# Will this change to a Trainium2 kernel pass its check?

The kernel runs 3 model parts in a row (unet, rnnt, qwen05) on the 8 cores of one Trainium2 chip. It is written with Tile and Bass and kept as a source tree under src/, which a build step joins into one file. The check builds it, runs it in the instruction-level simulator with the race detector on, and compares the outputs with a reference. The source before the change passes.

## The change

~~~diff
--- a/src/common/batch.py
+++ b/src/common/batch.py
@@ -1,6 +1,8 @@
-def batch(k, name, tile, dmas, engines):
+from src.common.order import queued
+def batch(k, name, tile, dmas, engines, after=None):
     sem = k.tc.alloc_semaphore(name)
     with k.tc.tile_critical(name=name, done={(sem, 16 * len(dmas)): [tile]}):
+        queued(k, k.tc.active_crit_inst, after)
         for n, (dst, src) in enumerate(dmas):
             engines[n % len(engines)].dma_start(out=dst, in_=src).then_inc(sem, 16)
     return tile
--- a/src/common/stream.py
+++ b/src/common/stream.py
@@ -9,34 +9,38 @@
 FIRST += [(f"qwen_{n}{l}", wide(128, 7)) for l in range(2) for n in "kv"]
 SECOND = [(f"qwen_{n}{l}", wide(c, t)) for l in range(2) for n, c, t in (("q", 896, 7), ("o", 896, 7), ("gate", 608, 7), ("up", 608, 7), ("down", 896, 5))]
 PLACES = lay(*RING, FIRST) | lay(*RING, SECOND)
+class Load:
+    def __init__(self, name, tiles, n, pieces):
+        self.name, self.tiles, self.n, self.pieces = name, tiles, n, pieces
+def matrix(name, w, blocks=1):
+    (rows, n), pieces = w.shape, []
+    full, rest = divmod(rows, P)
+    src = w[: full * P, :].rearrange("(t p) n -> p t n", p=P)
+    for b in range(blocks):
+        cols = slice(b * n // blocks, (b + 1) * n // blocks)
+        pieces.append(((slice(0, P), slice(0, full), cols), src[:, :, cols]))
+    if rest:
+        pieces.append(((slice(0, rest), slice(full, full + 1), slice(0, n)), w[full * P :, :].rearrange("(t p) n -> p t n", t=1)))
+    return Load(name, full + (rest > 0), n, pieces)
 class Stream:
-    def __init__(self, k):
+    def __init__(self, k, loads, windows):
         self.k, self.tiles, self.count = k, {}, 0
+        self.loads, self.windows = {load.name: load for load in loads}, dict(windows)
         self.sems = [k.tc.alloc_semaphore(f"stream_{n}") for n in range(SEMS)]
-        self.gate = None
-    def load(self, name, tiles, n, pieces):
-        for _ in self.steps(name, tiles, n, pieces):
-            pass
-    def steps(self, name, tiles, n, pieces):
-        k, tc = self.k, self.k.tc
-        w = self.tiles[name] = k.sb("w_" + name, [P, tiles, n], BF16, at=PLACES[name])
-        for at, (rows, mid, src) in enumerate(pieces):
-            sem = self.sems[self.count % SEMS]
-            self.count += 1
-            with tc.tile_critical(name=f"load_{name}{at}", done={(sem, 16): [w]}):
-                behind(k, tc.active_crit_inst, self.gate)
-                k.nc.sync.dma_start(out=w[rows, mid, :], in_=src).then_inc(sem, 16)
-            yield w
-    def parts(self, name, w, parts=1):
-        full, rest = divmod(w.shape[0], P)
-        src, step = w[: full * P, :].rearrange("(t p) n -> p t n", p=P), -(-full // parts)
-        pieces = [(slice(0, P), slice(a, min(a + step, full)), src[:, a : min(a + step, full), :]) for a in range(0, full, step)]
-        if rest:
-            pieces.append((slice(0, rest), slice(full, full + 1), w[full * P :, :].rearrange("(t p) n -> p t n", t=1)))
-        return self.steps(name, full + (rest > 0), w.shape[1], pieces)
-    def matrix(self, name, w):
-        for _ in self.parts(name, w):
-            pass
+    def window(self, name, gate=None):
+        for item in self.windows.pop(name, "").split():
+            load, _, piece = item.partition("/")
+            for n in [int(piece)] if piece else range(len(self.loads[load].pieces)):
+                self._send(self.loads[load], n, gate)
+    def _send(self, load, n, gate):
+        k, tc, (index, src) = self.k, self.k.tc, load.pieces[n]
+        if load.name not in self.tiles:
+            self.tiles[load.name] = k.sb("w_" + load.name, [P, load.tiles, load.n], BF16, at=PLACES[load.name])
+        w, sem = self.tiles[load.name], self.sems[self.count % SEMS]
+        self.count += 1
+        with tc.tile_critical(name=f"load_{load.name}_{n}", done={(sem, 16): [w]}):
+            behind(k, tc.active_crit_inst, gate)
+            k.nc.sync.dma_start(out=w[index], in_=src).then_inc(sem, 16)
     def __getitem__(self, name):
         return self.tiles[name]
 
--- a/src/common/vectors.py
+++ b/src/common/vectors.py
@@ -2,7 +2,7 @@
 from src.common.shapes import BF16, F32, P
 def rows_of(v):
     return v.rearrange("(t p) -> t p", p=P)
-def load_rows(k, name, rows, engines):
+def load_rows(k, name, rows, engines, after=None):
     total = sum(ap.shape[0] for _, ap in rows)
     stage, at, where, dmas = k.sb(name + "_rows", [total, P], BF16), 0, {}, []
     for key, ap in rows:
@@ -13,7 +13,7 @@
         dmas.append((dst, ap))
         where[key] = (at, n)
         at += n
-    return batch(k, name + "_rows", stage, dmas, engines), where
+    return batch(k, name + "_rows", stage, dmas, engines, after), where
 def columns(k, name, loaded, bank):
     stage, where = loaded
     total = stage.shape[0]
--- a/src/qwen/attention.py
+++ b/src/qwen/attention.py
@@ -5,11 +5,11 @@
 def value_tiles(k, h, every):
     nc, ps = k.nc, k.ps("vt_ps", [P, EACH, P], bank=6, dtype=BF16)
     flat, out = k.sb(f"v_flat{h}", [P, EACH, CORES, RUN], BF16), k.sb(f"v_keys{h}", [P, EACH, P], BF16)
-    nc.gpsimd.tensor_copy(flat[:], every[:, :, 1, :].rearrange("p r (i s) -> p i r s", i=EACH))
+    first = nc.gpsimd.tensor_copy(flat[:], every[:, :, 1, :].rearrange("p r (i s) -> p i r s", i=EACH))
     for i in range(EACH):
         nc.tensor.transpose(ps[:, i, :], flat[:, i].rearrange("p r s -> p (r s)"), k.consts.ident[:])
     nc.vector.tensor_copy(out[:], ps[:])
-    return out
+    return out, first
 def attention(k, h, q, keys, values, tables):
     nc, mix = k.nc, k.sb(f"q_mix{h}", [P, PER, OWN], BF16)
     keys = [every[:, :, 0, :].rearrange("p r (i s) -> p i r s", s=RUN) for every in keys]
--- a/src/qwen/feed.py
+++ b/src/qwen/feed.py
@@ -13,28 +13,30 @@
     return every
 def units(k, l, h, every):
     nc, hid = k.nc, k.sb(f"hid{h}", [P, len(UNIT_TILES), TOKENS], BF16)
-    rows = every[:].rearrange("p r (t n) -> p t r n", t=TILES)
+    rows, first = every[:].rearrange("p r (t n) -> p t r n", t=TILES), None
     for m, size in enumerate(UNIT_TILES):
         ps = k.ps("unit_ps", [P, 2, CORES, OWN], bank=m % 2)
         for n, name in enumerate(("gate", "up")):
             w = k.stream[f"qwen_{name}{l}"]
             for t in range(TILES):
-                nc.tensor.matmul(ps[:size, n], lhsT=w[:, t, m * P : m * P + size], rhs=rows[:, t], start=t == 0, stop=t == TILES - 1)
+                mm = nc.tensor.matmul(ps[:size, n], lhsT=w[:, t, m * P : m * P + size], rhs=rows[:, t], start=t == 0, stop=t == TILES - 1)
+                first = first or mm
         gate = k.sb(f"gate{m % 2}", [P, TOKENS], F32)
         flat = ps[:size].rearrange("p n r t -> p n (r t)")
         nc.scalar.activation(out=gate[:size], in_=flat[:, 0], func=ACT.Tanh, scale=0.5)
         nc.vector.scalar_tensor_tensor(out=gate[:size], in0=gate[:size], scalar=1.0, in1=flat[:, 0], op0=ALU.add, op1=ALU.mult)
         nc.vector.tensor_tensor(out=hid[:size, m, :], in0=gate[:size], in1=flat[:, 1], op=ALU.mult)
-    return hid
+    return hid, first
 def add_units(k, l, h, x, hid, name):
     nc, w = k.nc, k.stream[f"qwen_down{l}"]
     part = k.sb(f"part{h}", [P, CORES, TILES * OWN], BF16)
-    by_tile = part[:].rearrange("p r (t n) -> p t r n", t=TILES)
+    by_tile, first = part[:].rearrange("p r (t n) -> p t r n", t=TILES), None
     for m in range(TILES):
         ps = k.ps("wd_ps", [P, CORES, OWN], bank=2 + m % 2)
         for t, size in enumerate(UNIT_TILES):
-            nc.tensor.matmul(ps[:], lhsT=w[:size, t, m * P : (m + 1) * P], rhs=hid[:size, t].rearrange("p (r n) -> p r n", r=CORES),
-                             start=t == 0, stop=t == len(UNIT_TILES) - 1)
+            mm = nc.tensor.matmul(ps[:], lhsT=w[:size, t, m * P : (m + 1) * P], rhs=hid[:size, t].rearrange("p (r n) -> p r n", r=CORES),
+                                  start=t == 0, stop=t == len(UNIT_TILES) - 1)
+            first = first or mm
         (nc.scalar.copy if m % 2 else nc.vector.tensor_copy)(by_tile[:, m], ps[:])
     parts = k.sb(f"parts{h}", [P, CORES, TILES * OWN], BF16)
     scatter(k, parts[:], part[:], "R p S f -> S p R f", stream=f"parts{h}")
@@ -43,5 +45,5 @@
         nc.tensor.matmul(tot[:], lhsT=k.consts.half[:], rhs=parts[:, r, :], start=r == 0, stop=r == CORES - 1)
     out = k.sb(name, [P, TILES, OWN], F32)
     nc.vector.tensor_tensor(out=out[:], in0=tot[:].rearrange("p (t n) -> p t n", t=TILES), in1=x[:], op=ALU.add)
-    return out
+    return out, first
 
--- a/src/qwen/layer.py
+++ b/src/qwen/layer.py
@@ -11,20 +11,22 @@
     def prepare(self):
         self.tables.prepare(self.k)
         self.vec = self.tables.vec
-    def weights(self, l):
-        load.weights(self.k, l)
     def begin(self, h, y1):
         self.x[h] = first_rows(self.k, h, y1)
     def attend(self, l, h):
         k = self.k
         q, every = project_half(k, l, h, self.x[h], self.vec, self.tables)
-        self.keys[l][h], self.values[l][h] = every, value_tiles(k, h, every)
+        self.keys[l][h], self.values[l][h], first = every, *value_tiles(k, h, every)
+        k.stream.window(f"keys{l}{h}", first)
         mix, self.last_act = attention(k, h, q, self.keys[l][: h + 1], self.values[l][: h + 1], self.tables)
         self.x[h] = add_attention(k, l, h, self.x[h], mix, f"q_xb{h}")
         self.rows = spread_rows(k, l, h, self.x[h], self.vec)
         return self.rows
     def feed(self, l, h, rows):
-        self.x[h] = add_units(self.k, l, h, self.x[h], units(self.k, l, h, rows), f"q_xa{h}")
+        hid, first = units(self.k, l, h, rows)
+        self.k.stream.window(f"units{l}{h}", first)
+        self.x[h], first = add_units(self.k, l, h, self.x[h], hid, f"q_xa{h}")
+        self.k.stream.window(f"down{l}{h}", first)
     def end(self, h):
         result(self.k, h, self.x[h])
 
--- a/src/qwen/load.py
+++ b/src/qwen/load.py
@@ -2,16 +2,16 @@
 from concourse import bass
 from src.common.batch import batch
 from src.common.shapes import ALU, BF16, D, F32, P
+from src.common.stream import Load, matrix
 from src.common.vectors import columns, load_rows, rows_of
 from src.qwen.config import CH, GROUPS, LAYERS, NEVER, PER, RUN, SCALE, TILES, WINDOWS
-def weights(k, l):
-    s, ins = k.stream, k.ins
-    for name in "kvq":
-        s.matrix(f"qwen_{name}{l}", ins["qwen05_w_" + name][l])
-    w_o = ins["qwen05_w_o"][l].rearrange("(g m d) n -> g d m n", g=GROUPS, m=PER)
-    s.load(f"qwen_o{l}", TILES, CH, [(slice(g * D, g * D + D), slice(0, TILES), w_o[g]) for g in range(GROUPS)])
-    for name in ("gate", "up", "down"):
-        s.matrix(f"qwen_{name}{l}", ins["qwen05_w_" + name][l])
+def loads(ins):
+    out = []
+    for l in range(LAYERS):
+        out += [matrix(f"qwen_{name}{l}", ins["qwen05_w_" + name][l]) for name in ("k", "v", "q", "gate", "up", "down")]
+        w_o = ins["qwen05_w_o"][l].rearrange("(g m d) n -> g d m n", g=GROUPS, m=PER)
+        out.append(Load(f"qwen_o{l}", TILES, CH, [((slice(g * D, g * D + D), slice(0, TILES), slice(0, CH)), w_o[g]) for g in range(GROUPS)]))
+    return out
 def vectors(k):
     rows = []
     for l in range(LAYERS):
--- a/src/rnnt/load.py
+++ b/src/rnnt/load.py
@@ -1,18 +1,12 @@
 from concourse import bass
 from src.common.batch import batch
 from src.common.shapes import BF16, P
+from src.common.stream import matrix
 from src.common.vectors import load_rows, rows_of
 from src.rnnt.config import CH, RUN, VECTORS
-class Weights:
-    def __init__(self, k):
-        self.k, self.parts = k, k.stream.parts("rnnt_in", k.ins["rnnt_w_in"][:, :], 5)
-    def part(self, n):
-        for _ in range(n):
-            next(self.parts)
-    def rest(self):
-        self.part(2)
-        for name in ("back", "o", "mup", "mdown"):
-            self.k.stream.matrix("rnnt_" + name, self.k.ins["rnnt_w_" + name][:, :])
+def loads(ins):
+    blocks = {"in": 4, "back": 4}
+    return [matrix("rnnt_" + name, ins["rnnt_w_" + name][:, :], blocks.get(name, 1)) for name in ("in", "back", "o", "mup", "mdown")]
 def vectors(k):
     return load_rows(k, "rnnt_vec", [(key, rows_of(k.ins["rnnt_" + key][:])) for key in VECTORS], [k.nc.sync])
 def gate_bias(k):
--- a/src/schedule.py
+++ b/src/schedule.py
@@ -1,40 +1,41 @@
 from src.common.consts import Consts
 from src.common.stream import Stream
 from src.qwen.layer import Qwen
+from src.qwen.load import loads as qwen_loads
 from src.rnnt.layer import Rnnt
-from src.rnnt.load import Weights
+from src.rnnt.load import loads as rnnt_loads
 from src.unet.layer import Unet
+from src.unet.load import loads as unet_loads
+from src.windows import WINDOWS
 A, B = 0, 1
 def run(k):
     pid = k.nc.partition_id()
-    k.stream = Stream(k)
+    k.stream = Stream(k, unet_loads(k.ins) + rnnt_loads(k.ins) + qwen_loads(k.ins), WINDOWS)
     k.consts = Consts(k)
     unet, rnnt, qwen = Unet(k, pid), Rnnt(k, pid), Qwen(k, pid)
     unet.begin()
     with k.tc.issue_after(unet.sent.ins):
         unet.prepare()
+    unet.first()
+    with k.tc.issue_after(unet.sent.ins):
         rnnt.prepare()
         qwen.prepare()
-    weights = Weights(k)
-    y0, rows0 = unet.run([lambda: weights.part(1), lambda: weights.part(2)])
-    weights.rest()
-    qwen.weights(0)
-    rows0.send()
+    y0, rows0 = unet.run()
     rnnt.begin(y0)
     rnnt.step(0)
+    rows0.send()
     rnnt.step(1)
     qwen.begin(A, rnnt.finish(A))
     rnnt.step(2)
     rnnt.step(3)
     sent_a = qwen.attend(0, A)
     qwen.begin(B, rnnt.finish(B))
-    qwen.weights(1)
     sent_b = qwen.attend(0, B)
     qwen.feed(0, A, sent_a)
-    rnnt.rows[A].send()
     sent_a = qwen.attend(1, A)
     qwen.feed(0, B, sent_b)
-    rnnt.rows[B].send()
+    for rows in rnnt.rows:
+        rows.send()
     sent_b = qwen.attend(1, B)
     qwen.feed(1, A, sent_a)
     qwen.end(A)
--- a/src/unet/attention.py
+++ b/src/unet/attention.py
@@ -19,7 +19,7 @@
             m_ps = k.ps("mix_ps", [P, OWN], bank=6 + j % 2)
         first = accumulate(nc, m_ps[part, :], ((v_all[:, i, h * D : h * D + D], pt[:, i, :]) for i in range(RUNS)))
         if h == 2 * CHUNKS[-1][0]:
-            k.stream.gate = first
+            k.stream.window("values", first)
         if half:
             nc.scalar.activation(out=mix[:, j, :], in_=m_ps[:], func=ACT.Identity, bias=vec["b_v"][:, j : j + 1], scale=1.0)
     return mix
--- a/src/unet/layer.py
+++ b/src/unet/layer.py
@@ -12,20 +12,22 @@
     def __init__(self, k, pid):
         self.k, self.x_rows = k, load.own_rows(k, pid)
         load_table(k, ACT.Silu)
-        load.conv_weights(k, "c1")
-        self.vec_rows, self.edges = load.vectors(k), load.edges(k, pid)
+        k.stream.window("start")
+        self.edges = load.edges(k, pid)
     def begin(self):
-        self.xT, sums = turned_rows(self.k, self.x_rows)
+        self.xT, sums, last = turned_rows(self.k, self.x_rows)
+        self.vec_rows = load.vectors(self.k, last)
         self.every, self.sent = share_sums(self.k, sums)
     def prepare(self):
         self.groups = group_matrix(self.k, TILES, GROUPS, GSIZE)
         self.vec = columns(self.k, "unet_vec", self.vec_rows, bank=7)
-    def run(self, in_windows):
+    def first(self):
+        self.y, sums = first_half(self.k, self.xT, self.every, self.vec, self.groups, self.edges)
+        self.every, self.sent = share_sums(self.k, sums)
+    def run(self):
         k, vec, groups = self.k, self.vec, self.groups
-        y, sums = first_half(k, self.xT, self.every, vec, groups, self.edges, in_windows[0])
-        x2, sums = second_half(k, self.xT, y, share_sums(k, sums)[0], vec, groups, self.edges)
+        x2, sums = second_half(k, self.xT, self.y, self.every, vec, groups, self.edges)
         h, ready = normed(k, x2, share_sums(k, sums)[0], vec, groups)
-        in_windows[1]()
         q, k_all, v_all = qkv(k, h, ready, vec)
         return finish(k, x2, attention(k, q, k_all, v_all, vec), vec)
 
--- a/src/unet/load.py
+++ b/src/unet/load.py
@@ -2,17 +2,15 @@
 from concourse import bass
 from src.common.batch import batch
 from src.common.shapes import BF16, F32, P
+from src.common.stream import matrix
 from src.common.vectors import load_rows, rows_of
 from src.unet.config import CH, ROWS, RUN, RUNS, VECTORS, WIDE
-def conv_weights(k, name):
-    for tap in range(3):
-        k.stream.matrix(f"{name}_{tap}", k.ins[f"unet_w_{name}"][tap])
-def attention_weights(k):
-    for name in "kvqo":
-        k.stream.matrix(f"unet_{name}", k.ins[f"unet_w_{name}"][:, :])
-def vectors(k):
+def loads(ins):
+    return [matrix(f"{c}_{tap}", ins[f"unet_w_{c}"][tap]) for c in ("c1", "c2") for tap in range(3)] + [
+        matrix(f"unet_{name}", ins[f"unet_w_{name}"][:, :]) for name in "kvqo"]
+def vectors(k, after):
     rows = [(key, rows_of(k.ins["unet_" + key][0, :] if key == "time" else k.ins["unet_" + key][:])) for key in VECTORS]
-    return load_rows(k, "unet_vec", rows, [k.nc.sync])
+    return load_rows(k, "unet_vec", rows, [k.nc.scalar], after)
 def own_rows(k, pid):
     x, out = k.ins["unet_x"], k.sb("x_rows", [WIDE, CH], BF16)
     at = pid * RUN
--- a/src/unet/qkv.py
+++ b/src/unet/qkv.py
@@ -8,7 +8,8 @@
 WARM = 7
 def normed(k, x2, every, vec, groups):
     nc = k.nc
-    a, b, k.stream.gate, last = group_scale(k, every, groups, vec["g_at"], vec["b_at"], COUNT, EPS, bank=7)
+    a, b, first, last = group_scale(k, every, groups, vec["g_at"], vec["b_at"], COUNT, EPS, bank=7)
+    k.stream.window("norm3", first)
     h = k.sb("h3", [P, TILES, OWN], BF16)
     for j in range(TILES):
         if j % 2:
--- a/src/unet/resnet.py
+++ b/src/unet/resnet.py
@@ -4,7 +4,6 @@
 from src.common.shapes import ACT, ALU, AX, BF16, F32, P
 from src.common.warm import warm
 from src.unet.config import COUNT, EPS, MID, OWN, RUNS, TILES, WIDE
-from src.unet.load import attention_weights, conv_weights
 WARM = 9
 def runs(view):
     return view.rearrange("p (i q) -> p i q", i=RUNS)
@@ -16,9 +15,9 @@
     nc.vector.tensor_copy(xT[:], ps[:, :, :WIDE])
     inner = xT[:].rearrange("p t (i q) -> p t i q", i=RUNS)[:, :, :, 2:18]
     for j in range(TILES):
-        nc.scalar.activation(out=runs(sq[:]), in_=inner[:, j], func=ACT.Square, accum_out=sums[:, 1, j : j + 1])
+        last = nc.scalar.activation(out=runs(sq[:]), in_=inner[:, j], func=ACT.Square, accum_out=sums[:, 1, j : j + 1])
     nc.vector.tensor_reduce(out=sums[:, 0, :], in_=inner, axis=AX.XY, op=ALU.add)
-    return xT, sums
+    return xT, sums, last
 def silu(k, name, x, a, b, cols, edges):
     h = k.sb(name, [P, TILES, cols], BF16)
     n = (cols // RUNS - 16) // 2
@@ -33,13 +32,12 @@
              for t in range(TILES) for tap in range(3)]
     queued(k, accumulate(k.nc, runs(ps[:]), pairs).ins, ready)
     return runs(ps[:])
-def first_half(k, xT, every, vec, groups, edges, then):
+def first_half(k, xT, every, vec, groups, edges):
     nc = k.nc
     bias, sq = k.sb("cbias", [P, TILES], F32), k.sb("gn_sq", [P, OWN], F32)
     nc.vector.tensor_tensor(out=bias[:], in0=vec["b_c1c"], in1=vec["time"], op=ALU.add)
-    a, b, k.stream.gate, last = group_scale(k, every, groups, vec["g_r1"], vec["b_r1"], COUNT, EPS, bank=7)
-    conv_weights(k, "c2")
-    then()
+    a, b, first, last = group_scale(k, every, groups, vec["g_r1"], vec["b_r1"], COUNT, EPS, bank=7)
+    k.stream.window("norm1", first)
     ready = warm(k, WARM, last)
     h = silu(k, "h1", xT, a, b, WIDE, edges)
     y, sums = k.sb("y1", [P, TILES, MID], F32), k.sb("gn_sums", [P, 2, TILES], F32)
@@ -52,8 +50,8 @@
     return y, sums
 def second_half(k, xT, y, every, vec, groups, edges):
     nc, sq = k.nc, k.sb("gn_sq", [P, OWN], F32)
-    a, b, k.stream.gate, last = group_scale(k, every, groups, vec["g_r2"], vec["b_r2"], COUNT, EPS, bank=7)
-    attention_weights(k)
+    a, b, first, last = group_scale(k, every, groups, vec["g_r2"], vec["b_r2"], COUNT, EPS, bank=7)
+    k.stream.window("norm2", first)
     ready = warm(k, WARM, last)
     h = silu(k, "h2", y, a, b, MID, edges)
     x2, sums = k.sb("x2", [P, TILES, OWN], F32), k.sb("gn_sums", [P, 2, TILES], F32)
--- /dev/null
+++ b/src/windows.py
@@ -0,0 +1,13 @@
+WINDOWS = {
+    "start": "c1_0 c1_1",
+    "norm1": "c1_2 c2_0 c2_1 c2_2",
+    "norm2": "unet_k unet_v unet_q",
+    "norm3": "unet_o rnnt_in/0",
+    "values": "rnnt_in/1 rnnt_in/2 rnnt_in/3 rnnt_back rnnt_o rnnt_mup rnnt_mdown qwen_k0 qwen_v0 qwen_q0 qwen_o0 qwen_gate0 qwen_up0",
+    "keys00": "qwen_down0",
+    "units00": "qwen_k1 qwen_v1 qwen_q1",
+    "down00": "qwen_o1",
+    "units01": "qwen_gate1",
+    "down01": "qwen_up1 qwen_down1",
+}
+
~~~

## Review

The change itself moves weight loads into named windows. This opening look asks how src/common/stream.py places the weights and what SEMS is.

~~~text
$ cat -n src/common/stream.py | sed -n '1,60p'
1	from src.common.arena import RING, lay
2	from src.common.order import behind
3	from src.common.shapes import BF16, P
4	SEMS = 12
5	def wide(n, tiles):
6	    return n * tiles * 2
7	FIRST = [(f"{c}_{tap}", wide(640, 5)) for c in ("c1", "c2") for tap in range(3)] + [("unet_" + n, wide(640, 5)) for n in "kvqo"]
8	FIRST += [("rnnt_in", wide(2560, 5)), ("rnnt_back", wide(2560, 5)), ("rnnt_o", wide(640, 5)), ("rnnt_mup", wide(1280, 5)), ("rnnt_mdown", wide(640, 10))]
9	FIRST += [(f"qwen_{n}{l}", wide(128, 7)) for l in range(2) for n in "kv"]
10	SECOND = [(f"qwen_{n}{l}", wide(c, t)) for l in range(2) for n, c, t in (("q", 896, 7), ("o", 896, 7), ("gate", 608, 7), ("up", 608, 7), ("down", 896, 5))]
11	PLACES = lay(*RING, FIRST) | lay(*RING, SECOND)
12	class Stream:
13	    def __init__(self, k):
14	        self.k, self.tiles, self.count = k, {}, 0
15	        self.sems = [k.tc.alloc_semaphore(f"stream_{n}") for n in range(SEMS)]
16	        self.gate = None
17	    def load(self, name, tiles, n, pieces):
18	        for _ in self.steps(name, tiles, n, pieces):
19	            pass
20	    def steps(self, name, tiles, n, pieces):
21	        k, tc = self.k, self.k.tc
22	        w = self.tiles[name] = k.sb("w_" + name, [P, tiles, n], BF16, at=PLACES[name])
23	        for at, (rows, mid, src) in enumerate(pieces):
24	            sem = self.sems[self.count % SEMS]
25	            self.count += 1
26	            with tc.tile_critical(name=f"load_{name}{at}", done={(sem, 16): [w]}):
27	                behind(k, tc.active_crit_inst, self.gate)
28	                k.nc.sync.dma_start(out=w[rows, mid, :], in_=src).then_inc(sem, 16)
29	            yield w
30	    def parts(self, name, w, parts=1):
31	        full, rest = divmod(w.shape[0], P)
32	        src, step = w[: full * P, :].rearrange("(t p) n -> p t n", p=P), -(-full // parts)
33	        pieces = [(slice(0, P), slice(a, min(a + step, full)), src[:, a : min(a + step, full), :]) for a in range(0, full, step)]
34	        if rest:
35	            pieces.append((slice(0, rest), slice(full, full + 1), w[full * P :, :].rearrange("(t p) n -> p t n", t=1)))
36	        return self.steps(name, full + (rest > 0), w.shape[1], pieces)
37	    def matrix(self, name, w):
38	        for _ in self.parts(name, w):
39	            pass
40	    def __getitem__(self, name):
41	        return self.tiles[name]
~~~

The lines showed 12 stream semaphores shared in rotation and two lists, FIRST and SECOND, laid over one RING, so SECOND weights overlap FIRST weights. This look asks how lay places the lists and what bytes RING covers in src/common/arena.py.

~~~text
$ cat -n src/common/arena.py | sed -n '1,60p'
1	from src.common.shapes import F32, P, nbytes
2	RING = 0, 154368
3	KEEP = 154368, 158528
4	ACTS = 158528, 212480
5	BANK = 2048
6	def lay(start, end, items):
7	    out, at = {}, start
8	    for name, size in items:
9	        out[name], at = at, at + (size + 31) // 32 * 32
10	    assert at <= end, f"plan needs {at - end} bytes more"
11	    return out
12	class Arena:
13	    def __init__(self, sbuf, psum, plan):
14	        self.sbuf, self.psum, self.plan = sbuf, psum, plan
15	    def sb(self, name, shape, dtype=F32, at=None):
16	        at = self.plan[name] if at is None else at
17	        return self.sbuf.tile(list(shape), dtype, name=name, tag=name, offset=at)
18	    def ps(self, name, shape, bank, dtype=F32):
19	        cols = 1
20	        for n in shape[1:]:
21	            cols *= n
22	        assert shape[0] <= P and bank * BANK + cols * nbytes(dtype) <= 8 * BANK, name
23	        return self.psum.tile(list(shape), dtype, name=name, tag=f"{name}{bank}", offset=bank * BANK)
~~~

src/common/stream.py imports RING and lay from src/common/arena.py and behind from src/common/order.py. This look asks what behind and queued in src/common/order.py add, and what they do with a None gate.

~~~text
$ cat -n src/common/order.py | sed -n '1,60p'
1	from concourse import mybir
2	SYNC = mybir.DependencyInfo(mybir.DependencyClass.Sync, mybir.DependencyReason.DATA)
3	QUEUE = mybir.DependencyInfo(mybir.DependencyClass.NoSync, mybir.DependencyReason.SCHED_ONLY)
4	def behind(k, ins, other):
5	    if other is not None:
6	        k.tc.add_manual_dep(ins, other.ins.name, SYNC, reason="held back")
7	def queued(k, ins, other):
8	    if other is not None:
9	        k.tc.add_manual_dep(ins, other.ins.name, QUEUE, reason="queued")
~~~

src/common/order.py showed behind adding a Sync dependency and queued a NoSync one, both doing nothing on None. RING starts at 0 in src/common/arena.py, so the layouts of FIRST and SECOND both start there. This look asks which pages of docs/ describe the done argument and semaphore values.

~~~text
$ grep -rnE 'tile_critical|done=|`done`|issue_after|offset=' docs
(library or docs, not printed)
~~~

The search pointed to docs/trainium-docs/programming-models/02-tile.md, lines 118 to 177, on sections with done entries. This look asks what those lines require when sections share a semaphore.

~~~text
$ cat -n docs/trainium-docs/programming-models/02-tile.md | sed -n '132,180p'
(library or docs, not printed)
~~~

The search also pointed to docs/trainium-docs/programming-models/02-tile.md, lines 44 to 66, on tiles placed by offset. This look asks what a first write waits for, and what happens to a tile whose bytes a later tile takes.

~~~text
$ cat -n docs/trainium-docs/programming-models/02-tile.md | sed -n '46,92p'
(library or docs, not printed)
~~~

With done=, a section's values start at its entry, and an increment that this core makes on a listed semaphore is held until the section before has its full count. A pool tile placed by offset gets its first write after the last use of the tiles that were written before it on shared bytes. This look searches src/, to see where the SBUF plan passed to Arena is kept.

~~~text
$ grep -rnE 'lay\(|PLAN|plan|Arena\(' src
src/qwen/plan.py:11:PLAN = lay(*SHARED, [(f"{name}{h}", 3584) for h in range(2) for name in ("part", "parts")]) | lay(*REST, ITEMS)
src/qwen/plan.py:13:    PLAN[f"q_out{h}"] = PLAN[f"q_h{h}"]
src/qwen/plan.py:14:    PLAN[f"rows2{h}"] = PLAN[f"h_all{h}"]
src/qwen/plan.py:15:    PLAN[f"v_flat{h}"] = PLAN[f"q_xg{h}"]
src/main.py:5:from src.qwen import plan as qwen_plan
src/main.py:6:from src.rnnt import plan as rnnt_plan
src/main.py:7:from src.unet import plan as unet_plan
src/main.py:9:PLAN = consts.PLAN | unet_plan.PLAN | rnnt_plan.PLAN | qwen_plan.PLAN
src/main.py:18:        run(Kernel(tc, ins, outs, Arena(sbuf, psum, PLAN)))
src/common/arena.py:6:def lay(start, end, items):
src/common/arena.py:10:    assert at <= end, f"plan needs {at - end} bytes more"
src/common/arena.py:13:    def __init__(self, sbuf, psum, plan):
src/common/arena.py:14:        self.sbuf, self.psum, self.plan = sbuf, psum, plan
src/common/arena.py:16:        at = self.plan[name] if at is None else at
src/common/stream.py:11:PLACES = lay(*RING, FIRST) | lay(*RING, SECOND)
src/common/consts.py:3:PLAN = lay(*KEEP, [("ident", 256), ("half", 256), ("ones", 256), ("twice", 256), ("b_in", 256), ("warm", 32), ("unet_vec", 272), ("unet_vec_rows", 256), ("rnnt_vec", 256), ("rnnt_vec_rows", 256),
src/rnnt/plan.py:2:from src.qwen.plan import SHARED
src/rnnt/plan.py:7:PLAN = lay(*SHARED, ITEMS)
src/rnnt/plan.py:8:PLAN["x_twice"] = PLAN["r_x1"]
src/unet/plan.py:2:from src.qwen.plan import REST, SHARED
src/unet/plan.py:3:from src.rnnt.plan import FIRST
src/unet/plan.py:10:PLAN = lay(SHARED[0] + sum(size for _, size in FIRST), SHARED[1], EARLY) | lay(*REST, LATE)
src/unet/plan.py:11:PLAN["mask_f"], PLAN["trig_rows"] = PLAN["mix"], PLAN["q_own"]
~~~

The search showed the plans in src/qwen/plan.py, src/rnnt/plan.py, src/unet/plan.py and src/common/consts.py. The change also moves the calls of rows0.send and rnnt rows send in src/schedule.py. The send calls need their definition, which the change does not show. This look asks where src/common defines send, scatter and share_sums, and which calls to dma_start and send exist there.

~~~text
$ grep -rnE 'def |dma_start|\.send\(|scatter\(|gather\(|share\(|issue_after' src/common
src/common/norm.py:4:def rsqrt(nc, y, v, t):
src/common/norm.py:10:def column_sums(k, name, x, bank):
src/common/norm.py:16:def over_tiles(x, tiles):
src/common/norm.py:18:def over_rows(x, rows):
src/common/warm.py:4:def warm(k, n, after):
src/common/output.py:5:    def __init__(self, k, n, part, own, ch):
src/common/output.py:7:    def turn(self, y, bank=7):
src/common/output.py:14:    def send(self):
src/common/output.py:16:        gather(self.k, self.every[:, :, :, :], self.rows[:], "R (i s) c -> S i R s c", stream="rows", s=RUN)
src/common/output.py:17:    def store(self, engine, after=None):
src/common/output.py:20:        dma = engine.dma_start(out=out, in_=self.every[:, :, :, :])
src/common/arena.py:6:def lay(start, end, items):
src/common/arena.py:13:    def __init__(self, sbuf, psum, plan):
src/common/arena.py:15:    def sb(self, name, shape, dtype=F32, at=None):
src/common/arena.py:18:    def ps(self, name, shape, bank, dtype=F32):
src/common/stream.py:5:def wide(n, tiles):
src/common/stream.py:13:    def __init__(self, k):
src/common/stream.py:17:    def load(self, name, tiles, n, pieces):
src/common/stream.py:20:    def steps(self, name, tiles, n, pieces):
src/common/stream.py:28:                k.nc.sync.dma_start(out=w[rows, mid, :], in_=src).then_inc(sem, 16)
src/common/stream.py:30:    def parts(self, name, w, parts=1):
src/common/stream.py:37:    def matrix(self, name, w):
src/common/stream.py:40:    def __getitem__(self, name):
src/common/batch.py:1:def batch(k, name, tile, dmas, engines):
src/common/batch.py:5:            engines[n % len(engines)].dma_start(out=dst, in_=src).then_inc(sem, 16)
src/common/order.py:4:def behind(k, ins, other):
src/common/order.py:7:def queued(k, ins, other):
src/common/consts.py:6:    def __init__(self, k):
src/common/consts.py:16:def load_table(k, func):
src/common/vectors.py:3:def rows_of(v):
src/common/vectors.py:5:def load_rows(k, name, rows, engines):
src/common/vectors.py:17:def columns(k, name, loaded, bank):
src/common/matmul.py:1:def accumulate(nc, out, pairs):
src/common/matmul.py:4:def project(nc, out, w, m, act, size=128):
src/common/exchange.py:3:def gather(k, dst, src, pattern, stream="main", **sizes):
src/common/exchange.py:5:def scatter(k, dst, src, pattern, stream="main", **sizes):
src/common/exchange.py:7:def _send(k, dst, src, stream, sizes, **word):
src/common/groupnorm.py:4:def group_matrix(k, tiles, groups, size):
src/common/groupnorm.py:19:def share_sums(k, sums):
src/common/groupnorm.py:25:    gather(k, every[:], own[:].rearrange("p h s t -> p (h s t)"), "R p f -> S p R f")
(47 lines in all)
~~~

The gather of src/common/exchange.py carries the moved sends. This look asks which semaphores and stream name a send takes.

~~~text
$ cat -n src/common/exchange.py | sed -n '1,30p'
1	from src.common.shapes import CORES
2	ALL = [list(range(CORES))]
3	def gather(k, dst, src, pattern, stream="main", **sizes):
4	    _send(k, dst, src, stream, sizes, repeat=pattern)
5	def scatter(k, dst, src, pattern, stream="main", **sizes):
6	    _send(k, dst, src, stream, sizes, rearrange=pattern)
7	def _send(k, dst, src, stream, sizes, **word):
8	    with k.tc.collective(replica_groups=ALL, shared_outs=[dst], sems=1, stream=stream) as cc:
9	        (recv,) = cc.sems
10	        inc = cc.remote_dma_broadcast_einops(dst, src, remote_sem=recv, sizes=sizes or None, **word)
11	        cc.wait_inc(recv, inc, acquire=[dst])
~~~

Each send opens a collective with sems=1 under its stream name. Line 11 of src/unet/plan.py put mask_f on mix and trig_rows on q_own. This look asks which banks, tiles and queues their preparation in src/qwen/load.py uses, now after first_half.

~~~text
$ cat -n src/qwen/load.py | sed -n '15,66p'
15	def vectors(k):
16	    rows = []
17	    for l in range(LAYERS):
18	        rows += [((name, l), rows_of(k.ins["qwen05_" + name][l])) for name in ("g_a", "b_k", "b_v", "g_m")]
19	        rows.append((("b_q", l), k.ins["qwen05_b_q"][l].rearrange("(g m d) -> m g d", g=GROUPS, m=PER)))
20	    return load_rows(k, "qwen_vec", rows, [k.nc.sync])
21	def trig_rows(k, pid):
22	    rows = k.sb("trig_rows", [WINDOWS * RUN, 2, 4, 32], BF16)
23	    dmas = [(rows[i * RUN : (i + 1) * RUN, n, 0, :], k.ins["qwen05_" + name][bass.ds(pid * RUN + i * P, RUN), :])
24	            for n, name in enumerate(("cos", "sin")) for i in range(WINDOWS)]
25	    return batch(k, "trig_rows", rows, dmas, [k.nc.sync])
26	def trig(k, rows):
27	    nc, own = k.nc, WINDOWS * RUN
28	    nc.vector.tensor_copy(rows[:, :, 1:4, :], rows[:, :, 0:1, :].to_broadcast([own, 2, 3, 32]))
29	    ps = k.ps("trig_ps", [P, 2, own], bank=6, dtype=BF16)
30	    for n in range(2):
31	        nc.tensor.transpose(ps[:, n, :], rows[:, n].rearrange("t a b -> t (a b)"), k.consts.ident[:own, :own])
32	    out = k.sb("trig", [P, 4, own], BF16)
33	    nc.vector.tensor_copy(out[:, 0:2, :], ps[:])
34	    nc.vector.tensor_scalar(out=out[:, 2:4, :], in0=ps[:], scalar1=SCALE, scalar2=None, op0=ALU.mult)
35	    return out
36	def mask_rows(k, pid):
37	    table = np.where(np.arange(P)[:, None] >= np.arange(P)[None, :], 0.0, NEVER).astype(np.float32)
38	    dram, rows = k.nc.inline_tensor(table, name="qwen_mask"), k.sb("mask_f", [RUN, P], F32)
39	    return batch(k, "qwen_mask", rows, [(rows[:], dram[bass.ds(pid * RUN, RUN), :])], [k.nc.sync])
40	def mask(k, full):
41	    nc, rows = k.nc, k.sb("mask", [RUN, P], BF16)
42	    nc.vector.tensor_copy(rows[:], full[:])
43	    spread = k.sb("spread", [RUN, PER, RUN], BF16)
44	    nc.gpsimd.memset(spread[:], 0.0)
45	    nc.gpsimd.affine_select(out=spread[:], in_=spread[:], pattern=[[0, PER], [-1, RUN]], compare_op=ALU.not_equal, fill=1.0, base=0, channel_multiplier=1)
46	    return rows, spread
47	def rotation(k):
48	    nc, rot = k.nc, k.sb("rot", [P, GROUPS, 2, 32], BF16)
49	    nc.gpsimd.memset(rot[:], 0.0)
50	    for half, base, fill in ((0, -32, -1.0), (1, 0, 1.0)):
51	        view = rot[:, :, half, :]
52	        nc.gpsimd.affine_select(out=view, in_=view, pattern=[[-D, GROUPS], [-1, 32]], compare_op=ALU.not_equal, fill=fill, base=base, channel_multiplier=1)
53	    return rot[:].rearrange("p g h d -> p (g h d)")
54	class Tables:
55	    def __init__(self, k, pid):
56	        self.vec_rows, self.trig_rows, self.mask_rows = vectors(k), trig_rows(k, pid), mask_rows(k, pid)
57	    def prepare(self, k):
58	        self.vec, self.trig, self.rot = columns(k, "qwen_vec", self.vec_rows, bank=7), trig(k, self.trig_rows), rotation(k)
59	        self.mask, self.spread = mask(k, self.mask_rows)
~~~

Lines 15 to 59 of src/qwen/load.py put the row loads on sync, transposes in banks 6 and 7, and read trig_rows and mask_f inside prepare. This look asks what lib/concourse/tile.py says about the stream argument of collective, its ready signals and whether send order matters.

~~~text
$ grep -rnE '[Rr]eady signal|`stream`|stream=|same stream|one stream' lib/concourse/tile.py
(library or docs, not printed)
~~~

The search pointed to lib/concourse/tile.py, lines 605 to 624, which place the ready signal and transfers on the Pool queue. This look asks what ordering those lines promise between streams and between two sends on one stream.

~~~text
$ cat -n lib/concourse/tile.py | sed -n '600,660p'
(library or docs, not printed)
~~~

Lines 603 to 631 of lib/concourse/tile.py keep the ready signals and transfers of collectives that share barrier semaphores in program order on Pool. Lines 623 to 627 count a ring slot taken by both among what can order collectives of two streams on the same groups. Which sends share a ring slot here is not settled. Does the changed kernel pass, with ring-slot waits weighed as open?

## Verdict

1. The change requests weights in named windows, splits rnnt_in and rnnt_back by columns, loads unet vectors on scalar, traces unet.first before the rnnt and qwen preparation, and sends rows0 and rnnt.rows[A] later.
2. Before, each load passed the stream's gate attribute, None at first and set anew in unet, to behind. Now each window but start passes its own gate to behind, a Sync dependency; by docs 02-tile.md line 48, the first write of a tile placed by offset also waits for the last use of tiles written before it on shared bytes.
3. Ring bytes (stream.py 7-11): q0, o0, gate0 and up0 end at 33600 + 8512 = 42112, over c1, c2 and unet_k (38400 to 44800), whose readers are likely all traced before attention. down0, q1, o1, gate1, up1 and down1 follow unet.run and rnnt.step(3), so unet and rnnt_in, rnnt_back readers come first.
4. Semaphores: 12 rotate; by 02-tile.md lines 147, 157 and 174, listed values count from section entry, and an increment on a listed semaphore, unless from another core, waits for the previous section's full count.
5. Preparation: mask_f and trig_rows (unet/plan.py 11) are read in prepare (qwen/load.py 58-59), still before mix and q_own are written.
6. Heaviest risk: a blocked Pool or sync queue. Gates are traced before their loads; tile.py 605-611 has the ready signals and transfers of collectives that share barrier semaphores keep their program order on the Pool queue. Ring-slot waits remain open, likely harmless. It likely passes.

Forecast: passes.

## The check

~~~text
tile_stack_unet_rnnt_qwen05.py: 40 modules, 1057 lines
Relative error of output 0 in the simulator: 2.689e-03
Relative error of output 1 in the simulator: 3.582e-03
Relative error of output 2 in the simulator: 4.074e-03
1 passed
~~~

## What the pass rests on

The changed kernel passed, with relative errors of 2.689e-03, 3.582e-03 and 4.074e-03, so the forecast held. Safety likely rests most on the order of tenants in the shared ring bytes, set in src/windows.py. What does the check report when qwen_q1 is opened ahead of unet_o, whose bytes it shares?

SECOND is laid over FIRST from byte 0. qwen_q1 takes 51072 to 51072 + 12544 = 63616, and unet_o takes 57600 to 64000. The window order lets unet_o be written and read before qwen_q1 is first written. With qwen_q1 opened in norm3 ahead of unet_o, the first write of unet_o must wait for the last use of qwen_q1 in layer 1, which itself needs the unet output that unet_o produces. Tile's scheduler should find these tile slots waiting on each other and refuse the build.

~~~diff
--- a/src/windows.py
+++ b/src/windows.py
@@ -2,10 +2,10 @@
     "start": "c1_0 c1_1",
     "norm1": "c1_2 c2_0 c2_1 c2_2",
     "norm2": "unet_k unet_v unet_q",
-    "norm3": "unet_o rnnt_in/0",
+    "norm3": "qwen_q1 unet_o rnnt_in/0",
     "values": "rnnt_in/1 rnnt_in/2 rnnt_in/3 rnnt_back rnnt_o rnnt_mup rnnt_mdown qwen_k0 qwen_v0 qwen_q0 qwen_o0 qwen_gate0 qwen_up0",
     "keys00": "qwen_down0",
-    "units00": "qwen_k1 qwen_v1 qwen_q1",
+    "units00": "qwen_k1 qwen_v1",
     "down00": "qwen_o1",
     "units01": "qwen_gate1",
     "down01": "qwen_up1 qwen_down1",
~~~

Deadlock at the build: Tile's scheduler should report a tile slot wait, likely naming w_unet_o and w_qwen_q1, and the 8 cores should never run, so no relative error is likely to be printed.

~~~text
tile_stack_unet_rnnt_qwen05.py: 40 modules, 1057 lines
E   concourse.bass_interp.DeadlockException: Deadlock detected!
E   Tile w_qwen_gate1_3351 (needed by I-4329, InstRemoteWaitInc from src/common/stream.py:41) is waiting for a slot of tag 'w_qwen_gate1' (without tag= or offset=, a tile's tag is its name) of pool 'arena' (bufs=1); live tiles on the bytes of that tag's free slots: w_rnnt_in_706.
E   Tile w_qwen_up1_3423 (needed by I-4334, InstRemoteWaitInc from src/common/stream.py:41) is waiting for a slot of tag 'w_qwen_up1' (without tag= or offset=, a tile's tag is its name) of pool 'arena' (bufs=1); live tiles on the bytes of that tag's free slots: w_rnnt_back_977, w_rnnt_in_706.
E   Tile w_qwen_down1_3428 (needed by I-4339, InstRemoteWaitInc from src/common/stream.py:41) is waiting for a slot of tag 'w_qwen_down1' (without tag= or offset=, a tile's tag is its name) of pool 'arena' (bufs=1); live tiles on the bytes of that tag's free slots: w_rnnt_back_977.
E   Tile kv_all0_2070 (needed by I-2072, InstRemoteDMABroadcastHostgenTriggerAnt from src/common/exchange.py:8) is waiting for a slot of tag 'kv_all0' (without tag= or offset=, a tile's tag is its name) of pool 'arena' (bufs=1); live tiles on the bytes of that tag's free slots: x2_564.
E   Tile w_unet_o_701 (needed by I-4204, InstRemoteWaitInc from src/common/stream.py:41) is waiting for a slot of tag 'w_unet_o' (without tag= or offset=, a tile's tag is its name) of pool 'arena' (bufs=1); live tiles on the bytes of that tag's free slots: w_qwen_q1_696.
E   If tiles on the same bytes must be live at the same time, give one of them other bytes, for example with offset= or a larger ring window.
Core 0 deadlocked waiting for tile slot w_qwen_gate1_3351 (space=SB, bytes=1089536, tag=Some("w_qwen_gate1_arena_95")) in I-4329
Core 0 deadlocked waiting for tile slot w_qwen_up1_3423 (space=SB, bytes=1089536, tag=Some("w_qwen_up1_arena_95")) in I-4334
Core 0 deadlocked waiting for tile slot w_qwen_down1_3428 (space=SB, bytes=1146880, tag=Some("w_qwen_down1_arena_95")) in I-4339
Core 0 deadlocked waiting for tile slot kv_all0_2070 (space=SB, bytes=131072, tag=Some("kv_all0_arena_95")) in I-2072
Core 0 deadlocked waiting for tile slot w_unet_o_701 (space=SB, bytes=819200, tag=Some("w_unet_o_arena_95")) in I-4204
(cores stuck: [0]; every core's waits and its program are in check.log)
1 failed
~~~

## Why

src/common/stream.py lays FIRST and SECOND over the same RING, so w_qwen_q1 (bytes 51072 to 63616) and w_unet_o (57600 to 64000) overlap. By 02-tile.md line 48, the first write of a tile placed by offset is held until tiles that were written before it on shared bytes are past their last use. The version that passed lists unet_o in norm3 and qwen_q1 in units00, opened in qwen.feed(0, A), after unet.run. With qwen_q1 ahead of unet_o in norm3, the build deadlocked: w_unet_o waited for bytes of the live w_qwen_q1. The runs do not isolate the gates, stream semaphores, later sends or moved preparation. In the source before the change and the version that passed, the load of unet_o was traced ahead of that of qwen_q1; with the two reversed, the build deadlocked.

Read before the verdict: src/common/stream.py:1-60, src/common/arena.py:1-60, src/common/order.py:1-60, docs/trainium-docs/programming-models/02-tile.md:132-180, docs/trainium-docs/programming-models/02-tile.md:46-92, src/common/exchange.py:1-30, src/qwen/load.py:15-66, lib/concourse/tile.py:600-660.
